# Will this change to a Trainium2 kernel pass its check?

The kernel runs 3 model parts in a row (fastc, vitl, phimoe) on the 8 cores of one Trainium2 chip. It is written with Tile and Bass and kept as a source tree under src/, which a build step joins into one file. The check builds it, runs it in the instruction-level simulator with the race detector on, and compares the outputs with a reference. The source before the change passes.

## The change

~~~diff
--- a/src/fastc/config.py
+++ b/src/fastc/config.py
@@ -12,6 +12,9 @@
 SCALE = 0.125
 W_F1UP = Weight("w_f1up", "fastc_w_f1up", D, HID, "cols", 4)
 W_F1DOWN = Weight("w_f1down", "fastc_w_f1down", HID, D, "rows", 4)
+W_Q = Weight("w_q", "fastc_w_q", D, D)
+W_K = Weight("w_k", "fastc_w_k", D, D)
+W_V = Weight("w_v", "fastc_w_v", D, D)
 W_O = Weight("w_o", "fastc_w_o", D, D)
 W_PW1 = Weight("w_pw1", "fastc_w_pw1", D, 2 * D)
 W_PW2 = Weight("w_pw2", "fastc_w_pw2", D, D)
@@ -19,15 +22,6 @@
 W_F2DOWN = Weight("w_f2down", "fastc_w_f2down", HID, D, "rows", 4)
 FFN1 = dict(tag="f1", gain="g_f1", bias="b_f1", up=W_F1UP, b_up="b_f1up", down=W_F1DOWN, b_down="b_f1down", n=WIN)
 FFN2 = dict(tag="f2", gain="g_f2", bias="b_f2", up=W_F2UP, b_up="b_f2up", down=W_F2DOWN, n=OUT)
-EARLY = [("g_f1", 4), ("b_f1", 4), ("b_f1up", 16), ("b_f1down", 4), ("g_a", 4), ("b_a", 4), ("b_qk", 1)]
+EARLY = [("g_f1", 4), ("b_f1", 4), ("b_f1up", 16), ("b_f1down", 4), ("g_a", 4), ("b_a", 4), ("b_qk", 8)]
 LATE = [("b_o", 4), ("g_c", 4), ("b_c", 4), ("b_pw1", 8), ("taps", 36), ("g_dw", 4), ("b_dw", 4), ("b_pw2", 4), ("g_f2", 4), ("b_f2", 4), ("b_f2up", 16)]
-ALL8 = ("core_a", "core_b", "hbm")
-SHARDS = {
-    "fastc_w_q": (None, ALL8),
-    "fastc_w_k": (None, ALL8),
-    "fastc_w_v": (None, ALL8),
-    "fastc_b_q": (ALL8,),
-    "fastc_b_k": (ALL8,),
-    "fastc_b_v": (ALL8,),
-}
 
--- a/src/fastc/ffn.py
+++ b/src/fastc/ffn.py
@@ -25,7 +25,7 @@
     half, xh = k.tile("half_b"), k.tile("xh")
     for m in range(c.CH):
         nc.vector.tensor_scalar(half[:, m : m + 1], k.col(f["b_down"], m), 0.5, None, OP.mult)
-        nc.gpsimd.tensor_scalar(xh[:, m, :], x[:, m, :], half[:, m : m + 1], None, OP.add)
+        nc.vector.tensor_scalar(xh[:, m, :], x[:, m, :], half[:, m : m + 1], None, OP.add)
     ps = [banks.next() for _ in range(c.CH)]
     for j in range(c.HID // 128):
         for m in range(c.CH):
--- a/src/fastc/load.py
+++ b/src/fastc/load.py
@@ -20,7 +20,7 @@
     ])
 def vectors(k, group, names, engine):
     get = lambda n: [(0, 0, params.whole(k.src(f"fastc_{n}")))]
-    row = lambda n, col: (0, col, k.src(f"fastc_{n}").rearrange("(o p) -> o p", o=1))
+    row = lambda n, col: (0, col, k.src(f"fastc_{n}").rearrange("(h d) -> h d", d=c.HEAD))
     special = {"b_qk": [row("b_q", 0), row("b_k", c.HEAD)], "taps": [(0, 0, k.src("fastc_taps").rearrange("j (c p) -> (j c) p", p=128))]}
     params.load(k, group, names, {n: special[n] if n in special else get(n) for n, _ in names}, engine)
 def rows(k):
@@ -31,14 +31,11 @@
 def early_weights(k):
     c.W_F1UP.load(k, range(2, 4))
     c.W_F1DOWN.load(k)
-    w = k.tile("w_qkv")
-    parts = [(w[:, :, i * 64 : i * 64 + 64], k.src(f"fastc_w_{n}").rearrange("(c p) n -> p c n", p=128)) for i, n in enumerate("qkv")]
-    k.stream.load([w], parts)
-def middle_weights(k):
-    for weight in (c.W_O, c.W_PW1, c.W_PW2, c.W_F2UP):
+    for weight in (c.W_V, c.W_Q, c.W_K):
         weight.load(k)
-def last_weights(k):
-    c.W_F2DOWN.load(k)
+def late_weights(k):
+    for weight in (c.W_O, c.W_PW1, c.W_PW2, c.W_F2UP, c.W_F2DOWN):
+        weight.load(k)
 def turn_window(k, ring):
     nc, tok, x0 = k.nc, k.tile("x_tok"), k.tile("x0")
     n = c.HALF
--- a/src/fastc/plan.py
+++ b/src/fastc/plan.py
@@ -14,19 +14,22 @@
         Buf("h_f1", wide(c.WIN), BF16, "f1", "f1"),
         Buf("hid_f1", [P, c.HID // P, c.WIN], BF16, "f1", "f1"),
         Buf("h_own", wide(c.OWN), BF16, "qkv", "qkv"),
-        Buf("h_all", [P, 8, c.CH, c.OWN], BF16, "start", "qkv"),
-        Buf("h_a", [P, c.CH, c.FIRST_B], BF16, "qkv", "qkv"),
-        Buf("cos_n", [P, 2, 10, 32], BF16, "start", "qkv"),
-        Buf("cos_r", [P, 2, 10, 4, 32], BF16, "qkv", "qkv"),
-        Buf("cos_t", [P, 2, 8, c.OWN], BF16, "qkv", "qkv"),
-        Buf("swap", [P, P], BF16, "qkv", "qkv"),
+        Buf("cos_n", [P, 2, 2, 32], BF16, "start", "qkv"),
+        Buf("cos_r", [P, 2, 2, 4, 32], BF16, "f1", "qkv"),
+        Buf("cos_t", [P, 2, c.OWN], BF16, "f1", "qkv"),
+        Buf("swap", [P, P], BF16, "f1", "qkv"),
+        Buf("w_qk", [P, c.CH, 8, P], BF16, "f1", "qkv"),
         Buf("qk", [P, 8, c.OWN], BF16, "qkv", "qkv"),
         Buf("qk_c", [P, 3, c.OWN], BF16, "qkv", "qkv"),
         Buf("qk_s", [P, 3, c.OWN], BF16, "qkv", "qkv"),
+        Buf("qk_own", [P, 8, c.OWN], BF16, "qkv", "attn"),
+        Buf("v_own_b", [P, c.D], BF16, "qkv", "attn"),
+        Buf("v_own_a", [c.A, c.D], BF16, "qkv", "attn"),
+        Buf("v_got_a", [c.A, 8, c.HEAD], BF16, "f1", "attn"),
         Buf("q_aug", [P, c.TOKENS], BF16, "f1", "attn"),
         Buf("k_aug", [P, c.TOKENS], BF16, "f1", "attn"),
         Buf("v_ext", [P, 10, c.HEAD + 1], BF16, "f1", "attn"),
-        Buf("bv_row", [P, c.HEAD], BF16, "start", "qkv"),
+        Buf("bv_row", [P, c.D], BF16, "start", "qkv"),
         Buf("mix_nat", [P, 1408], BF16, "f1", "mix"),
         Buf("mix_win", [P, 8, c.WIN], BF16, "mix", "mix"),
         Buf("mix_got", [P, 9, c.WIN], BF16, "start", "mix"),
@@ -49,10 +52,9 @@
         Buf("y0_a", [c.A, c.D], BF16, "leave", "v_mix"),
         Buf("y0_all_b", [P, 8, c.D], BF16, "leave", "v_mix"),
         Buf("y0_all_a", [c.A, 8, c.D], BF16, "leave", "v_mix"),
-        Buf("w_qkv", [P, c.CH, 192], BF16, "start", "qkv"),
     ]
-    for w, last in ((c.W_F1UP, "f1"), (c.W_F1DOWN, "f1"), (c.W_O, "mix"), (c.W_PW1, "conv"), (c.W_PW2, "conv"), (c.W_F2UP, "f2"), (c.W_F2DOWN, "leave")):
-        out += weight_bufs(w, "attn" if w is c.W_F2DOWN else "start", last, BF16)
+    for w, last in ((c.W_F1UP, "f1"), (c.W_F1DOWN, "f1"), (c.W_Q, "qkv"), (c.W_K, "qkv"), (c.W_V, "qkv"), (c.W_O, "mix"), (c.W_PW1, "conv"), (c.W_PW2, "conv"), (c.W_F2UP, "f2"), (c.W_F2DOWN, "leave")):
+        out += weight_bufs(w, "start" if last in ("f1", "qkv") else "attn", last, BF16)
     out += params.plan("early", c.EARLY, "start", "f1", "qkv") + params.plan("late", c.LATE, "start", "qkv", "f2")
     for tag, n, first, last in (("f1", c.WIN, "f1", "f1"), ("a", c.WIN, "qkv", "qkv"), ("c", c.WIN, "conv", "conv"), ("dw", c.OUT, "conv", "conv"), ("f2", c.OUT, "f2", "f2")):
         out += norm.plan(tag, c.CH, n, first, last)
--- a/src/fastc/qkv.py
+++ b/src/fastc/qkv.py
@@ -1,9 +1,9 @@
 from src.common import norm
-from src.common.consts import swap_halves
-from src.common.project import held_rows, held_weights
+from src.common.project import held_rows
 from src.common.types import ACT, OP, P
 from src.fastc import config as c
-CHUNKS = ((0, 3), (3, 6), (6, 8))
+GROUPS = ((0, 3), (3, 6), (6, 8))
+PARTS = (("b", c.A, c.B), ("a", 0, c.A))
 def constants(k):
     nc, q_aug, k_aug = k.nc, k.tile("q_aug"), k.tile("k_aug")
     nc.gpsimd.memset(q_aug[c.HEAD :, :], 0.0)
@@ -11,46 +11,55 @@
     nc.gpsimd.memset(k_aug[c.HEAD : c.HEAD + 1, :], 1.0)
     nc.gpsimd.memset(k.tile("v_ext")[:, :, c.HEAD : c.HEAD + 1], 1.0)
     nc.gpsimd.memset(k.tile("mix_nat")[:], 0.0)
-def spread(k, x, bank):
-    nc, own, al = k.nc, k.tile("h_own"), k.tile("h_all")
+def weights(k):
+    for at, w in ((0, c.W_Q), (c.HEAD, c.W_K)):
+        src = k.tile(f"{w.name}0")[:].rearrange("p c (h d) -> p c h d", d=c.HEAD)
+        k.nc.gpsimd.tensor_copy(k.tile("w_qk")[:, :, :, at : at + c.HEAD], src)
+def landing(k):
+    return [k.tile(n) for n in ("q_aug", "k_aug", "v_ext", "v_got_a")]
+def normed(k, x, bank):
+    nc, own = k.nc, k.tile("h_own")
     cen, rstd = norm.feature_norm(k, "a", x, bank, k.tile("mean512"))
     for at, src, n in ((0, c.HALO, c.A), (c.A, c.WIN_A + c.HALO, c.B)):
         r = rstd[:, src : src + n].unsqueeze(1).to_broadcast([P, c.CH, n])
         nc.vector.tensor_tensor(own[:, :, at : at + n], cen[:, :, src : src + n], r, OP.mult)
     for i in range(c.CH):
         nc.vector.tensor_scalar(own[:, i, :], own[:, i, :], k.col("g_a", i), k.col("b_a", i), OP.mult, OP.add)
-    k.exchange.everywhere(al[:], own[:], "R p c t -> S p R c t")
-def project(k, ring):
-    nc, al, w = k.nc, k.tile("h_all"), k.tile("w_qkv")
-    qk, qc, qs, table, swap = (k.tile(n) for n in ("qk", "qk_c", "qk_s", "cos_t", "swap"))
-    q_aug, k_aug, v = k.tile("q_aug"), k.tile("k_aug"), k.tile("v_ext")
-    swap_halves(k, swap, 32)
-    for lo, hi in CHUNKS:
-        n = (hi - lo) * c.OWN
-        view = lambda ps: ps[:, 0:n].rearrange("p (r t) -> p r t", t=c.OWN)
+def values(k, ring):
+    nc, own = k.nc, k.tile("h_own")
+    for part, at, n in PARTS:
         ps = ring.next()
-        first = held_weights(k, view(ps), w, lambda j: al[:, lo:hi, j, :], 0, 128)
-        lo or k.stream.gate(first)
-        nc.scalar.activation(qk[:, lo:hi, :], view(ps), ACT.Identity, bias=k.col("b_qk"))
+        held_rows(k, ps[0:n, :], lambda j: own[:, j, at : at + n], lambda j: c.W_V.at(k, j, 0, c.D), c.CH)
+        nc.vector.tensor_tensor(k.tile(f"v_own_{part}")[:], ps[0:n, :], k.tile("bv_row")[0:n, :], OP.add)
+def keys_and_queries(k, ring):
+    nc, own, w, table = k.nc, k.tile("h_own"), k.tile("w_qk"), k.tile("cos_t")
+    qk, qc, qs, out = (k.tile(n) for n in ("qk", "qk_c", "qk_s", "qk_own"))
+    for lo, hi in GROUPS:
+        n = hi - lo
+        view = lambda ps: ps[:, 0 : n * c.OWN].rearrange("p (r t) -> p r t", t=c.OWN)
+        ps = ring.next()
+        for h in range(lo, hi):
+            held_rows(k, view(ps)[:, h - lo, :], lambda j: w[:, j, h, :], lambda j: own[:, j, :], c.CH)
+        for h in range(lo, hi):
+            nc.scalar.activation(qk[:, h, :], view(ps)[:, h - lo, :], ACT.Identity, bias=k.col("b_qk", h))
         turned = ring.next()
-        nc.tensor.matmul(view(turned), lhsT=swap[:], rhs=qk[:, lo:hi, :], start=True, stop=True)
-        cut = lambda t: t[:, 0 : hi - lo, :]
-        nc.vector.tensor_tensor(cut(qc), qk[:, lo:hi, :], table[:, 0, lo:hi, :], OP.mult)
-        nc.vector.tensor_tensor(cut(qs), view(turned), table[:, 1, lo:hi, :], OP.mult)
-        for at, out in ((0, q_aug), (c.HEAD, k_aug)):
-            a, b = (t[at : at + c.HEAD, 0 : hi - lo, :] for t in (qc, qs))
-            for start, n_tok, own in ((0, c.A, slice(0, c.A)), (c.FIRST_B, c.B, slice(c.A, c.OWN))):
-                dst = out[0 : c.HEAD, start + n_tok * lo : start + n_tok * hi].rearrange("p (r t) -> p r t", t=n_tok)
-                nc.vector.tensor_tensor(dst, a[:, :, own], b[:, :, own], OP.add)
-    h_a = k.tile("h_a")
-    for j in range(c.CH):
-        nc.vector.tensor_copy(h_a[:, j, :].rearrange("p (r t) -> p r t", t=c.A), al[:, :, j, 0 : c.A])
-    bias = k.tile("bv_row")[:].unsqueeze(1).to_broadcast([P, 5, c.HEAD])
-    for b0 in (0, 5):
-        ps = ring.next()
-        for b in range(b0, b0 + 5):
-            at = (b - b0) * c.HEAD
-            tokens = lambda j: h_a[:, j, b * 128 : b * 128 + 128] if b < 2 else al[:, b - 2, j, c.A :]
-            held_rows(k, ps[:, at : at + c.HEAD], tokens, lambda j: w[:, j, 128:], c.CH)
-        nc.vector.tensor_tensor(v[:, b0 : b0 + 5, 0 : c.HEAD], ps[:, 0 : 5 * c.HEAD].rearrange("p (b d) -> p b d", d=c.HEAD), bias, OP.add)
+        nc.tensor.matmul(view(turned), lhsT=k.tile("swap")[:], rhs=qk[:, lo:hi, :], start=True, stop=True)
+        wide = lambda i: table[:, i, :].unsqueeze(1).to_broadcast([P, n, c.OWN])
+        nc.vector.tensor_tensor(qc[:, 0:n, :], qk[:, lo:hi, :], wide(0), OP.mult)
+        nc.vector.tensor_tensor(qs[:, 0:n, :], view(turned), wide(1), OP.mult)
+        nc.vector.tensor_tensor(out[:, lo:hi, :], qc[:, 0:n, :], qs[:, 0:n, :], OP.add)
+def send(k):
+    qk, v = k.tile("qk_own"), k.tile("v_ext")
+    heads = lambda t: t[:].rearrange("p (s d) -> p s d", d=c.HEAD)
+    pairs = [(v[:, 2:10, 0 : c.HEAD], heads(k.tile("v_own_b"))), (k.tile("v_got_a")[:], heads(k.tile("v_own_a")))]
+    for name, at in (("q_aug", 0), ("k_aug", c.HEAD)):
+        for part, first, n in PARTS:
+            start = c.FIRST_B if part == "b" else 0
+            dst = k.tile(name)[0 : c.HEAD, start : start + 8 * n].rearrange("p (r t) -> p r t", t=n)
+            pairs.append((dst, qk[at : at + c.HEAD, :, first : first + n]))
+    k.exchange.turn_over(pairs, "R p S t -> S p R t")
+def place(k):
+    v, got = k.tile("v_ext"), k.tile("v_got_a")
+    src = got[:].rearrange("p (b r) d -> p b r d", r=4)
+    return [k.nc.gpsimd.tensor_copy(v[r * c.A : r * c.A + c.A, 0:2, 0 : c.HEAD], src[:, :, r, :]) for r in range(4)][0]
 
--- a/src/fastc/rope.py
+++ b/src/fastc/rope.py
@@ -1,24 +1,29 @@
+from concourse import bass
+from src.common.consts import swap_halves
 from src.common.types import BF16, OP
 from src.fastc import config as c
 def load(k):
     nat = k.tile("cos_n")
-    copies = [(nat[:, i, :, :], k.src(f"fastc_{n}").rearrange("(b p) d -> p b d", p=128)) for i, n in enumerate(("cos", "sin"))]
+    pid = k.nc.sync.partition_id()
+    copies = []
+    for i, name in enumerate(("cos", "sin")):
+        src = k.src(f"fastc_{name}")
+        copies.append((nat[0 : c.A, i, 0, :], src[bass.ds(pid * c.A, c.A), :]))
+        copies.append((nat[:, i, 1, :], src[bass.ds(pid * c.B + c.FIRST_B, c.B), :]))
     k.stream.load([nat], copies)
-def make(k, ring):
-    nc, nat, rep, table = k.nc, k.tile("cos_n"), k.tile("cos_r"), k.tile("cos_t")
-    for g in range(4):
-        nc.gpsimd.tensor_copy(rep[:, 0, :, g, :], nat[:, 0, :, :])
-        nc.gpsimd.tensor_scalar(rep[:, 1, :, g, :], nat[:, 1, :, :], 1.0 if g % 2 else -1.0, None, OP.mult)
+def copies(k):
+    nc, nat, rep = k.nc, k.tile("cos_n"), k.tile("cos_r")
+    swap_halves(k, k.tile("swap"), 32)
+    for n, b in ((c.A, 0), (c.B, 1)):
+        for g in range(4):
+            nc.gpsimd.tensor_copy(rep[0:n, 0, b, g, :], nat[0:n, 0, b, :])
+            nc.gpsimd.tensor_scalar(rep[0:n, 1, b, g, :], nat[0:n, 1, b, :], 1.0 if g % 2 else -1.0, None, OP.mult)
+def turn(k, ring):
+    nc, rep, table = k.nc, k.tile("cos_r"), k.tile("cos_t")
+    ps = ring.next(BF16)
     for i in range(2):
-        for b0 in range(0, 10, 5):
-            ps = ring.next(BF16)
-            for b in range(b0, b0 + 5):
-                at = (b - b0) * 128
-                nc.tensor.transpose(ps[:, at : at + 128], rep[:, i, b, :, :].rearrange("p g d -> p (g d)"), k.tile("eye")[:])
-            for b in range(b0, b0 + 5):
-                at = (b - b0) * 128
-                if b < 2:
-                    nc.vector.tensor_copy(table[:, i, 4 * b : 4 * b + 4, 0 : c.A], ps[:, at : at + 128].rearrange("p (r a) -> p r a", a=c.A))
-                else:
-                    nc.vector.tensor_copy(table[:, i, b - 2, c.A :], ps[:, at : at + 128])
+        for b, n, at in ((0, c.A, 0), (1, c.B, c.A)):
+            out = ps[:, i * c.OWN + at : i * c.OWN + at + n]
+            nc.tensor.transpose(out, rep[0:n, i, b, :, :].rearrange("p g d -> p (g d)"), k.tile("eye")[0:n, 0:n])
+    nc.vector.tensor_copy(table[:].rearrange("p i t -> p (i t)"), ps[:, 0 : 2 * c.OWN])
 
--- a/src/main.py
+++ b/src/main.py
@@ -1,9 +1,8 @@
-from src.fastc import config as f_config
 from src.phimoe import config as p_config
 from src.schedule import run
 from src.vitl import config as v_config
 def input_shard_spec():
-    return {**f_config.SHARDS, **v_config.SHARDS, **p_config.SHARDS}
+    return {**v_config.SHARDS, **p_config.SHARDS}
 def tile_stack_fastc_vitl_phimoe_kernel(tc, ins, outs):
     run(tc, ins, outs)
 
--- a/src/schedule.py
+++ b/src/schedule.py
@@ -49,23 +49,27 @@
     f_load.rows(k)
     f_load.vectors(k, "late", f_config.LATE, k.nc.sync)
     f_conv.edges(k)
-    f_load.middle_weights(k)
     consts.make(k)
     f_load.turn_window(k, low)
     ar.enter("f1")
-    k.exchange.open(k.tile("h_all"))
+    k.exchange.open(*f_qkv.landing(k))
     f_qkv.constants(k)
+    f_rope.copies(k)
     hid = f_ffn.hidden(k, k.tile("x0"), f_config.FFN1, high, low, 2, lambda: turn(k, "early", high))
+    f_qkv.weights(k)
+    f_rope.turn(k, low)
     f_ffn.down(k, k.tile("x0"), k.tile("x1"), f_config.FFN1, hid, high)
     ar.enter("qkv")
-    f_qkv.spread(k, k.tile("x1"), high)
+    f_qkv.normed(k, k.tile("x1"), high)
+    f_qkv.values(k, low)
+    f_qkv.keys_and_queries(k, low)
+    f_qkv.send(k)
     turn(k, "late", low)
-    f_rope.make(k, low)
+    warm(k, 10, 3)
+    ar.enter("attn")
+    k.stream.gate(f_qkv.place(k))
     f_conv.diagonals(k)
-    warm(k, 20, 3)
-    f_qkv.project(k, high)
-    ar.enter("attn")
-    f_load.last_weights(k)
+    f_load.late_weights(k)
     v_load.first(k)
     k.exchange.open(k.tile("mix_got"))
     f_attend.run(k)
~~~

## Review

The diff reorders src/schedule.py, replaces the h_all gather by turn_over pairs into q_aug, k_aug, v_ext and v_got_a, and opens those four tiles before f_qkv.constants. This look, which follows from the schedule.py hunk, asks what order the unchanged source gives around stages, gates, exchanges and arenas.

~~~text
$ cat -n src/schedule.py | sed -n '1,80p'
1	from contextlib import ExitStack
2	from src.common import consts
3	from src.common.arena import Ring
4	from src.common.context import Ctx
5	from src.common.params import turn
6	from src.common.tables import LOGS, SILU, switch
7	from src.common.warm import warm
8	from src.fastc import attend as f_attend
9	from src.fastc import config as f_config
10	from src.fastc import conv as f_conv
11	from src.fastc import ffn as f_ffn
12	from src.fastc import leave as f_leave
13	from src.fastc import load as f_load
14	from src.fastc import mix as f_mix
15	from src.fastc import plan as f_plan
16	from src.fastc import qkv as f_qkv
17	from src.fastc import rope as f_rope
18	from src.phimoe import attend as p_attend
19	from src.phimoe import leave as p_leave
20	from src.phimoe import load as p_load
21	from src.phimoe import plan as p_plan
22	from src.phimoe import prepare as p_prepare
23	from src.phimoe import qkv as p_qkv
24	from src.vitl import attend as v_attend
25	from src.vitl import fold as v_fold
26	from src.vitl import leave as v_leave
27	from src.vitl import load as v_load
28	from src.vitl import mix as v_mix
29	from src.vitl import mlp as v_mlp
30	from src.vitl import plan as v_plan
31	from src.vitl import qkv as v_qkv
32	STAGES = ["start", "f1", "qkv", "attn", "mix", "conv", "f2", "leave", "v_in", "v_attn", "v_mix", "v_up", "v_down", "v_leave", "p_in", "p_attn", "p_out"]
33	def run(tc, ins, outs):
34	    with ExitStack() as stack:
35	        bufs = consts.plan("start", "p_out") + f_plan.bufs() + v_plan.bufs() + p_plan.bufs()
36	        k = Ctx(tc, ins, outs, stack, bufs, STAGES)
37	        with tc.manual_schedule():
38	            fastc(k)
39	            vitl(k)
40	            phimoe(k)
41	def fastc(k):
42	    ar = k.arena
43	    low, high, one = Ring(ar, [0, 1, 2, 3]), Ring(ar, [4, 5, 6, 7]), Ring(ar, [7])
44	    f_load.first_weights(k)
45	    f_load.window(k)
46	    f_load.vectors(k, "early", f_config.EARLY, k.nc.scalar)
47	    f_load.early_weights(k)
48	    f_rope.load(k)
49	    f_load.rows(k)
50	    f_load.vectors(k, "late", f_config.LATE, k.nc.sync)
51	    f_conv.edges(k)
52	    f_load.middle_weights(k)
53	    consts.make(k)
54	    f_load.turn_window(k, low)
55	    ar.enter("f1")
56	    k.exchange.open(k.tile("h_all"))
57	    f_qkv.constants(k)
58	    hid = f_ffn.hidden(k, k.tile("x0"), f_config.FFN1, high, low, 2, lambda: turn(k, "early", high))
59	    f_ffn.down(k, k.tile("x0"), k.tile("x1"), f_config.FFN1, hid, high)
60	    ar.enter("qkv")
61	    f_qkv.spread(k, k.tile("x1"), high)
62	    turn(k, "late", low)
63	    f_rope.make(k, low)
64	    f_conv.diagonals(k)
65	    warm(k, 20, 3)
66	    f_qkv.project(k, high)
67	    ar.enter("attn")
68	    f_load.last_weights(k)
69	    v_load.first(k)
70	    k.exchange.open(k.tile("mix_got"))
71	    f_attend.run(k)
72	    ar.enter("mix")
73	    f_mix.send(k)
74	    turn(k, "vitl", low)
75	    v_fold.run(k, high)
76	    warm(k, 8, 3)
77	    f_mix.project(k, k.tile("x1"), k.tile("x2"), low)
78	    ar.enter("conv")
79	    f_conv.gated(k, k.tile("x2"), high, low)
80	    v_load.second(k)
~~~

Alongside the schedule, the hunk of src/fastc/qkv.py calls k.exchange.turn_over where k.exchange.everywhere stood. This grep, which follows from that call and from k.exchange.open, asks where the exchange methods are defined, which other places call them, and where the stream gate is defined.

~~~text
$ grep -rnE 'exchange\.|def (open|turn_over|everywhere|gate|load)\b|stream\.gate|Exchange\(|Stream\(' src
src/vitl/mix.py:7:    k.exchange.turn_over([(got[:], k.tile("v_mix")[:])], "R p (S t) -> S p R t")
src/vitl/mix.py:19:        half or k.stream.gate(first)
src/vitl/qkv.py:20:    k.exchange.everywhere(al[:], own[:], "R p c t -> S p R c t")
src/vitl/qkv.py:29:            half or i or k.stream.gate(first)
src/schedule.py:56:    k.exchange.open(k.tile("h_all"))
src/schedule.py:70:    k.exchange.open(k.tile("mix_got"))
src/schedule.py:86:    k.exchange.open(k.tile("vx_all"))
src/schedule.py:103:    k.exchange.open(k.tile("v_got"))
src/schedule.py:133:    k.exchange.open(k.tile("p_all"))
src/common/params.py:10:def load(k, group, vectors, sources, engine=None):
src/common/stream.py:9:    def gate(self, inst):
src/common/stream.py:11:    def load(self, tiles, copies, engine=None):
src/common/stream.py:29:    def load(self, k, which=None):
src/common/exchange.py:6:    def open(self, *landing):
src/common/exchange.py:10:    def everywhere(self, out, src, pattern):
src/common/exchange.py:12:    def turn_over(self, pairs, pattern):
src/common/context.py:9:        self.flags, self.stream, self.exchange = Flags(tc), Stream(tc), Exchange(tc)
src/common/gather.py:3:    k.exchange.open(*[a for _, a in pairs])
src/common/gather.py:4:    k.exchange.send([(a[:], own) for own, a in pairs], repeat="R p f -> S p R f")
src/phimoe/leave.py:19:    k.exchange.everywhere(dst, k.tile("p_part")[:], "R b f -> S R b f")
src/build.py:158:def load(name):
src/fastc/mix.py:12:    k.exchange.turn_over(pairs, "R p S t -> S p R t")
src/fastc/mix.py:18:        m or k.stream.gate(first)
src/fastc/rope.py:3:def load(k):
src/fastc/qkv.py:22:    k.exchange.everywhere(al[:], own[:], "R p c t -> S p R c t")
src/fastc/qkv.py:33:        lo or k.stream.gate(first)
~~~

The schedule printed two opens, of h_all and mix_got, and no gate call, and the grep placed the exchange methods in src/common/exchange.py. This read, which follows from k.exchange.turn_over, asks what open makes ready, which semaphores and waits a send has, and in what order its pairs go.

~~~text
$ cat -n src/common/exchange.py | sed -n '1,60p'
1	from contextlib import ExitStack
2	from src.common.types import GROUPS
3	class Exchange:
4	    def __init__(self, tc):
5	        self.tc, self.stack, self.cc, self.landing = tc, None, None, []
6	    def open(self, *landing):
7	        assert self.cc is None
8	        self.stack, self.landing = ExitStack(), [t[:] for t in landing]
9	        self.cc = self.stack.enter_context(self.tc.collective(replica_groups=GROUPS, shared_outs=self.landing, sems=1))
10	    def everywhere(self, out, src, pattern):
11	        return self.send([(out, src)], repeat=pattern)
12	    def turn_over(self, pairs, pattern):
13	        return self.send(pairs, rearrange=pattern)
14	    def send(self, pairs, **how):
15	        (recv,) = self.cc.sems
16	        inc = sum(self.cc.remote_dma_broadcast_einops(out, src, remote_sem=recv, **how) for out, src in pairs)
17	        self.cc.wait_inc(recv, inc, acquire=self.landing)
18	        self.stack.close()
19	        self.cc = None
~~~

The grep placed gate and load of the weight stream in src/common/stream.py. This read, which follows from the gate on f_qkv.place and from late_weights, asks which engine issues the loads, what a gate adds to later loads and which slots they use.

~~~text
$ cat -n src/common/stream.py | sed -n '1,60p'
1	from concourse import mybir
2	from src.common.types import P
3	LANES = 12
4	SYNC = mybir.DependencyInfo(mybir.DependencyClass.Sync, mybir.DependencyReason.DATA)
5	class Stream:
6	    def __init__(self, tc):
7	        self.tc, self.nc, self.turn, self.after = tc, tc.nc, 0, None
8	        self.lanes = [tc.alloc_semaphore(f"stream{i}") for i in range(LANES)]
9	    def gate(self, inst):
10	        self.after = inst
11	    def load(self, tiles, copies, engine=None):
12	        engine = engine or self.nc.sync
13	        lane = self.lanes[self.turn % LANES]
14	        self.turn += 1
15	        done = {}
16	        with self.tc.tile_critical(name=f"load_{tiles[0].tensor.name if hasattr(tiles[0], 'tensor') else self.turn}", done=done) as section:
17	            for dst, src in copies:
18	                engine.dma_start(dst, src).then_inc(lane, 16)
19	            done[(lane, 16 * len(copies))] = [t[:] for t in tiles]
20	        if self.after is not None:
21	            self.tc.add_manual_dep(section, self.after.ins.name, SYNC, reason="stream gate")
22	class Weight:
23	    def __init__(self, name, source, rows, cols, axis="cols", pieces=1, part=P):
24	        self.name, self.source, self.axis, self.pieces, self.part = name, source, axis, pieces, part
25	        self.chunks, self.cols = rows // part, cols
26	        self.step = (cols if axis == "cols" else self.chunks) // pieces
27	    def shape(self):
28	        return [self.part, self.chunks, self.step] if self.axis == "cols" else [self.part, self.step, self.cols]
29	    def load(self, k, which=None):
30	        src = k.src(self.source).rearrange("(c p) n -> p c n", p=self.part)
31	        for i in range(self.pieces) if which is None else which:
32	            at = slice(i * self.step, (i + 1) * self.step)
33	            tile = k.tile(f"{self.name}{i}")
34	            k.stream.load([tile], [(tile[:], src[:, :, at] if self.axis == "cols" else src[:, at, :])])
35	    def at(self, k, chunk, lo, hi):
36	        if self.axis == "cols":
37	            i = lo // self.step
38	            return k.tile(f"{self.name}{i}")[:, chunk, lo - i * self.step : hi - i * self.step]
39	        i = chunk // self.step
40	        return k.tile(f"{self.name}{i}")[:, chunk - i * self.step, lo:hi]
~~~

The diff moves many tiles in the bufs of src/fastc/plan.py to other stages and gives new sizes. This read, which follows from the names k.arena and ar.enter in src/schedule.py, asks how the arena places tiles, when it releases them, and how PSUM rings hand out banks.

~~~text
$ cat -n src/common/arena.py | sed -n '1,80p'
1	from typing import NamedTuple
2	from src.common.types import F32, P, PSUM, width_of
3	SBUF_BYTES = 206 * 1024
4	BANK_BYTES = 2048
5	BANKS = 8
6	class Buf(NamedTuple):
7	    name: str
8	    shape: list
9	    dtype: object
10	    first: str
11	    last: str
12	    @property
13	    def nbytes(self):
14	        cells = 1
15	        for n in self.shape[1:]:
16	            cells *= n
17	        return -(-cells * width_of(self.dtype) // 32) * 32
18	def weight_bufs(w, first, last, dtype):
19	    each = lambda s, i: s if isinstance(s, str) else s[i]
20	    return [Buf(f"{w.name}{i}", w.shape(), dtype, each(first, i), each(last, i)) for i in range(w.pieces)]
21	def layout(bufs, stages):
22	    at = {s: i for i, s in enumerate(stages)}
23	    placed, where = [], {}
24	    order = sorted(bufs, key=lambda b: -b.nbytes * (1 + at[b.last] - at[b.first]))
25	    for b in order:
26	        lo, hi = at[b.first], at[b.last]
27	        assert lo <= hi, b
28	        busy = sorted((o, o + n) for o, n, f, l in placed if f <= hi and lo <= l)
29	        off = 0
30	        for start, end in busy:
31	            if off + b.nbytes <= start:
32	                break
33	            off = max(off, end)
34	        assert off + b.nbytes <= SBUF_BYTES, f"no room for {b.name}: {off} + {b.nbytes}"
35	        assert b.name not in where, b.name
36	        placed.append((off, b.nbytes, lo, hi))
37	        where[b.name] = off
38	    return where
39	class Arena:
40	    def __init__(self, tc, stack, bufs, stages):
41	        self.bufs = {b.name: b for b in bufs}
42	        self.where = layout(bufs, stages)
43	        self.sbuf = stack.enter_context(tc.tile_pool(name="arena", bufs=1))
44	        self.psum = stack.enter_context(tc.tile_pool(name="banks", bufs=1, space=PSUM))
45	        self.live, self.order, self.now = {}, list(stages), 0
46	    def enter(self, stage):
47	        assert self.order.index(stage) >= self.now, stage
48	        self.now = self.order.index(stage)
49	    def tile(self, name):
50	        b = self.bufs[name]
51	        span = self.order.index(b.first), self.order.index(b.last)
52	        assert span[0] <= self.now <= span[1], f"{name} used in stage {self.order[self.now]}, planned {b.first} to {b.last}"
53	        if name not in self.live:
54	            self.live[name] = self.sbuf.tile(b.shape, b.dtype, name=name, tag=name, offset=self.where[name])
55	        return self.live[name]
56	    def banks(self, first, count=1, dtype=F32):
57	        cols = count * BANK_BYTES // width_of(dtype)
58	        tag = f"bank{first}x{count}{dtype}"
59	        return self.psum.tile([P, cols], dtype, name=tag.replace(".", "_"), tag=tag, offset=first * BANK_BYTES)
60	class Ring:
61	    def __init__(self, arena, firsts, width=1):
62	        self.arena, self.firsts, self.width, self.turn = arena, list(firsts), width, 0
63	    def next(self, dtype=F32):
64	        first = self.firsts[self.turn % len(self.firsts)]
65	        self.turn += 1
66	        return self.arena.banks(first, self.width, dtype)
~~~

The earlier read showed one receive semaphore per exchange, summed increments over the pairs and an acquire of the whole landing; the arena places tiles by stage span and relies on Tile for reuse. Open hazards: memsets after open into landing tiles, the summed count, entry ordering, reused bytes. This grep, from tc.collective in src/common/exchange.py, asks where the library defines it.

~~~text
$ grep -rnE 'def (collective|wait_inc|remote_dma_broadcast_einops|remote_dma_broadcast|tile_critical|add_manual_dep)|shared_outs|acquire=|class .*Collective' lib/concourse
(library or docs, not printed)
~~~

The grep pointed to collective at line 7088 of lib/concourse/kernels/custom_comms/integration.py, and to several library users that pass shared outputs and an acquire. This read, which follows from that line, asks what the entry of the collective waits for on the landing tiles, and what it says of local writes to them between entry and acquire.

~~~text
$ cat -n lib/concourse/kernels/custom_comms/integration.py | sed -n '7088,7167p'
(library or docs, not printed)
~~~

Those lines describe another function, a routed collective; they did not show entry or acquire rules of TileContext.collective, although they name it. The open points remain: local memsets between entry and acquire, the release of shared outputs, and the count. This grep, following that name, asks what docs/ says of shared_outs, acquire and local writes.

~~~text
$ grep -rnE 'shared_outs|wait_inc|TileCollectiveContext|remote_dma_broadcast_einops' docs
(library or docs, not printed)
~~~

The docs lines gave no rule on local memsets after entry. This grep, following TileCollectiveContext, asks in which library file and line that class and its entry are defined.

~~~text
$ grep -rnE 'class TileCollectiveContext|def (collective|wait_inc)\(|shared_outs: |landing.*(writ|memset)|memset.*(shared|landing)' lib/concourse
(library or docs, not printed)
~~~

The grep pointed to class TileCollectiveContext at line 603 of lib/concourse/tile.py, with shared_outs at 692, wait_inc at 727 and collective at 2266. This read, which follows from those lines, asks what the class says of local writes to a shared output between entry and receive wait.

~~~text
$ cat -n lib/concourse/tile.py | sed -n '603,682p'
(library or docs, not printed)
~~~

The class text said that a collective puts both its ready signal and its transfers on the Pool queue. It did not say how a local write after entry is ordered with the arrivals. This read, which follows from wait_inc at 727, asks that.

~~~text
$ cat -n lib/concourse/tile.py | sed -n '688,767p'
(library or docs, not printed)
~~~

By the wait_inc text, what a core reads or writes later in the buffers it names in acquire= is held until the peers' data has arrived, as are its later writes into an SBUF write block shared with those buffers; the lines read do not order a memset traced before the wait with the arrivals. This grep, following that phrase, asks how large a write block is.

~~~text
$ grep -rnE '[Ww]rite[ -_]block|read-modify-write|partial write|[Ss]hared? (an? )?(SBUF )?(block|granule)' docs
(library or docs, not printed)
~~~

The grep in docs/ did not give the size of an SBUF write block. The exchange opens before the column memset of v_ext, so a clash of that memset with remote rows in one write block stays open and weighs most. Also open, unread: the byte layout of src/fastc/plan.py, src/common/params.py, src/fastc/attend.py, and the numeric limit on increments. Does the check report a data race?

## Verdict

1. The change replaces the gather into h_all by six turn_over pairs that land in q_aug, k_aug, v_ext and v_got_a.
2. Before, src/schedule.py:56 opened h_all, while f_qkv.constants wrote other tiles. Now open names q_aug, k_aug and v_ext, and constants memsets them afterwards on gpsimd.
3. Exchange.open (src/common/exchange.py:6-9) passes the landing as shared_outs. The library text puts the ready signal on the Pool queue; nothing read holds a peer's write behind a memset that comes after that signal. Exchange.send (14-19) acquires the whole landing only at wait_inc, traced after the memsets. Nothing read orders these memsets with a peer's arrival.
4. In q_aug and k_aug the memsets start at partition 64 and the arrivals take the partitions below, so those bytes are disjoint. In v_ext the memset takes column 64 of all ten rows, and columns 0 to 63 of rows 2 to 9 arrive remotely. A row is 65 elements of 2 bytes, so the two writes are adjacent and likely share an SBUF write block. The block size was not found, so this stays open and weighs most.
5. Count: one semaphore, the increments summed over all pairs (16-17). No mixing was seen.
6. Gate: place likely follows the arrivals, and late loads follow the first copy of place; no cycle was seen.
7. The layout of src/fastc/plan.py and the vector loads were not read and stay open. The memset against the arrivals likely comes out as a data race.

Forecast: data race.

## The check

~~~text
tile_stack_fastc_vitl_phimoe.py: 43 modules, 1464 lines
E   concourse.bass_interp.WorkerRaceCondition: Worker process crashed during simulation: 1 (exit code 1), 2 (exit code 1), 3 (exit code 1), 4 (exit code 1), 5 (exit code 1), 6 (exit code 1), 7 (exit code 1), 8 (exit code 1)
E   Worker 1 raised bass_rust.RaceCondition: Multi-core race on v_ext_312: prior op issued by core 0, current op issued by core 3 (detected on core 0)
E   WRITE(v_ext_312) without proper synchronization with prior op WRITE(v_ext_312) which is core 0 Pool instruction #11, but this WRITE is only synchronized with core 0 Pool instructions through #5.
E   The two writes touch different bytes of one aligned 4-byte SBUF block, which the hardware read-modify-writes as a unit.
E   Prior Instruction I-320 :  PL Memset wait:S[Pool_88]>=5 out=[dt.bfloat16@v_ext_312_set+64:[[650, 128], [65, 10]]] mode=Const constant=16256  layer=timed_kernel
E   Current Instruction I-699 :  PL RemoteDMABroadcastHostgenTriggerAnt wait:S[monotonic_255]>=R[Pool_monotonic_255_cnt] out=[dt.bfloat16@v_ext_312_set+130:[[650, 128], [65, 8], [1, 64]]] in=[dt.bfloat16@v_own_b_628_set:[[512, 128], [1, 512]]] contiguous_bytes=128 remote_sem=113 remote_sem_name=collective_0_88 local_sem_update=SyncUpdate(sync_type='semaphore', id=138, ant_name='DMAHOSTGEN1_88', update_mode='sem-add-imm', update_value=16, update_reg=None) src_stride_d=128 src_stride_i=262144 src_stride_j=0 dst_stride_s=130 dst_stride_i=262144 dst_stride_j=0 dim_i=128 dim_j=1 dst_shared=False cce=0 cce_dtype=0 replica_group_size=8 port_peer_only=False  layer=timed_kernel
E   Prior WRITE AP: PhysicalAccessPattern(ap=[[650, 128], [65, 10]], offset=64, dtype=dt.bfloat16, dynamic_ap_info=None, memref='v_ext_312', memsetref='v_ext_312_set', shape_register=None, bass_ap=None)
E   Current WRITE AP: PhysicalAccessPattern(ap=[[650, 128], [1, 64]], offset=325, dtype=dt.bfloat16, dynamic_ap_info=None, memref='v_ext_312', memsetref='v_ext_312_set', shape_register=None, bass_ap=None)
E   Shadow view of prior WRITE:65
E   Shadow view of current WRITE:475
E   Prior Instruction Traceback:
E     File "test_sim_stack_fastc_vitl_phimoe.py", line 1161, in test_tile_stack_fastc_vitl_phimoe
E       _rtest()
E     File "test_sim_stack_fastc_vitl_phimoe.py", line 867, in test_tile_stack_fastc_vitl_phimoe
E       _ret = tile_stack_fastc_vitl_phimoe_kernel(tc, ins, outs)
E     File "src/main.py:7, in tile_stack_fastc_vitl_phimoe_kernel
E       schedule__run(tc, ins, outs)
E     File "src/schedule.py:38, in schedule__run
E       schedule__fastc(k)
E     File "src/schedule.py:56, in schedule__fastc
E       fastc_qkv__constants(k)
E     File "src/fastc/qkv.py:12, in fastc_qkv__constants
E       nc.gpsimd.memset(k.tile("v_ext")[:, :, fastc_config__HEAD : fastc_config__HEAD + 1], 1.0)
E   Current Instruction Traceback:
E     File "test_sim_stack_fastc_vitl_phimoe.py", line 1161, in test_tile_stack_fastc_vitl_phimoe
E       _rtest()
E     File "test_sim_stack_fastc_vitl_phimoe.py", line 867, in test_tile_stack_fastc_vitl_phimoe
E       _ret = tile_stack_fastc_vitl_phimoe_kernel(tc, ins, outs)
E     File "src/main.py:7, in tile_stack_fastc_vitl_phimoe_kernel
E       schedule__run(tc, ins, outs)
E     File "src/schedule.py:38, in schedule__run
E       schedule__fastc(k)
E     File "src/schedule.py:66, in schedule__fastc
E       fastc_qkv__send(k)
E     File "src/fastc/qkv.py:60, in fastc_qkv__send
E       k.exchange.turn_over(pairs, "R p S t -> S p R t")
E     File "src/common/exchange.py:13, in turn_over
E       return self.send(pairs, rearrange=pattern)
E     File "src/common/exchange.py:16, in send
E       inc = sum(self.cc.remote_dma_broadcast_einops(out, src, remote_sem=recv, **how) for out, src in pairs)
...
E       trigger = self.tc.nc.gpsimd.remote_dma_broadcast_einops(
E     File "concourse/bass.py", line 830, in remote_dma_broadcast_einops
E   (The other workers' errors are in this exception's `raised`, and on stderr.)
1 failed
~~~

## Finding the cause

The check confirmed a data race: the constants memset of v_ext column 64 and the arriving rows share aligned 4-byte blocks, with the ready signal ahead of the memset. This read, which follows from the traceback lines 56 and 66 of src/schedule.py, asks whether constants can stand ahead of open within stage f1 in the changed source.

~~~text
$ cat -n src/schedule.py | sed -n '41,78p'
41	def fastc(k):
42	    ar = k.arena
43	    low, high, one = Ring(ar, [0, 1, 2, 3]), Ring(ar, [4, 5, 6, 7]), Ring(ar, [7])
44	    f_load.first_weights(k)
45	    f_load.window(k)
46	    f_load.vectors(k, "early", f_config.EARLY, k.nc.scalar)
47	    f_load.early_weights(k)
48	    f_rope.load(k)
49	    f_load.rows(k)
50	    f_load.vectors(k, "late", f_config.LATE, k.nc.sync)
51	    f_conv.edges(k)
52	    consts.make(k)
53	    f_load.turn_window(k, low)
54	    ar.enter("f1")
55	    k.exchange.open(*f_qkv.landing(k))
56	    f_qkv.constants(k)
57	    f_rope.copies(k)
58	    hid = f_ffn.hidden(k, k.tile("x0"), f_config.FFN1, high, low, 2, lambda: turn(k, "early", high))
59	    f_qkv.weights(k)
60	    f_rope.turn(k, low)
61	    f_ffn.down(k, k.tile("x0"), k.tile("x1"), f_config.FFN1, hid, high)
62	    ar.enter("qkv")
63	    f_qkv.normed(k, k.tile("x1"), high)
64	    f_qkv.values(k, low)
65	    f_qkv.keys_and_queries(k, low)
66	    f_qkv.send(k)
67	    turn(k, "late", low)
68	    warm(k, 10, 3)
69	    ar.enter("attn")
70	    k.stream.gate(f_qkv.place(k))
71	    f_conv.diagonals(k)
72	    f_load.late_weights(k)
73	    v_load.first(k)
74	    k.exchange.open(k.tile("mix_got"))
75	    f_attend.run(k)
76	    ar.enter("mix")
77	    f_mix.send(k)
78	    turn(k, "vitl", low)
~~~

The check's output shows the error of worker 1, shortened, and says that the other workers' errors are elsewhere. This grep, which follows from that output, asks whether check.log names any other tensor, or a second kind of race besides v_ext, that one patch would also have to cure.

~~~text
$ grep -rnE 'RaceCondition|Multi-core race|SemaphoreRace|without proper sync|aligned 4-byte|Prior Instruction I|Current Instruction I' check.log
31:bass_rust.RaceCondition: Multi-core race on v_ext_312: prior op issued by core 6, current op issued by core 3 (detected on core 6)
101:bass_rust.RaceCondition: Multi-core race on v_ext_312: prior op issued by core 4, current op issued by core 3 (detected on core 4)
171:bass_rust.RaceCondition: Multi-core race on v_ext_312: prior op issued by core 2, current op issued by core 3 (detected on core 2)
241:bass_rust.RaceCondition: Multi-core race on v_ext_312: prior op issued by core 3, current op issued by core 5 (detected on core 3)
311:bass_rust.RaceCondition: Multi-core race on v_ext_312: prior op issued by core 5, current op issued by core 3 (detected on core 5)
381:bass_rust.RaceCondition: Multi-core race on v_ext_312: prior op issued by core 7, current op issued by core 3 (detected on core 7)
452:bass_rust.RaceCondition: Multi-core race on v_ext_312: prior op issued by core 0, current op issued by core 3 (detected on core 0)
522:bass_rust.RaceCondition: Multi-core race on v_ext_312: prior op issued by core 1, current op issued by core 3 (detected on core 1)
(46 lines in all)
~~~

The class text read earlier left open which earlier work the ready signal waits for on shared outputs. This read, which follows from the earlier grep that pointed to collective at line 2266 of lib/concourse/tile.py, asks whether a memset traced ahead of open is completed before peers may write.

~~~text
$ cat -n lib/concourse/tile.py | sed -n '2266,2345p'
(library or docs, not printed)
~~~

Lines 55 and 56 show that constants can stand ahead of open in stage f1, and the check.log lines shown name v_ext alone, although the listing shows 8 of 46. The library lines showed collective passing shared_outs on to _collective_alloc, not which earlier work the ready signal waits for. Does the check pass once the column memset precedes the ready signal?

The message names two writes of v_ext in one aligned 4-byte block: the Memset I-320 of column 64 (src/fastc/qkv.py:12) and a peer's RemoteDMABroadcast I-699 from f_qkv.send. A row of v_ext is 65 two-byte elements, 130 bytes, so column 64 of row 4, element 324, at byte 648 shares its block with the first element of row 5, element 325, at byte 650, where the peer's write starts. The change set it off in src/schedule.py:55, where open now lists v_ext as a shared output, ahead of f_qkv.constants at line 56. The ready signal lets peers write before the memset: the memset is Pool instruction 11, and the peer's write is synchronized with Pool instructions through 5. The old open listed h_all, which constants does not write.

~~~diff
--- a/src/schedule.py
+++ b/src/schedule.py
@@ -52,8 +52,8 @@
     consts.make(k)
     f_load.turn_window(k, low)
     ar.enter("f1")
+    f_qkv.constants(k)
     k.exchange.open(*f_qkv.landing(k))
-    f_qkv.constants(k)
     f_rope.copies(k)
     hid = f_ffn.hidden(k, k.tile("x0"), f_config.FFN1, high, low, 2, lambda: turn(k, "early", high))
     f_qkv.weights(k)
~~~

The check likely passes. The memsets of q_aug, k_aug and v_ext are then traced ahead of open, which names these tiles as shared outputs, so each peer's write likely follows them. Two arriving rows of v_ext do not meet in one 4-byte block, because column 64 lies between them; the later copies of place follow the arrivals.

~~~text
tile_stack_fastc_vitl_phimoe.py: 43 modules, 1464 lines
Relative error of output 0 in the simulator: 3.958e-03
Relative error of output 1 in the simulator: 4.674e-03
Relative error of output 2 in the simulator: 5.963e-03
1 passed
~~~

The fix was run again with one part left out at a time (lines of the changed kernel):
- src/schedule.py:55: needed; without it: E   concourse.bass_interp.WorkerFailure: Worker process crashed during simulation: 1 (exit code 1), 2 (exit code 1), 3 (exit code 1), 5 (exit code 1), 6 (exit code 1), 7 (exit code 1), 8 (exit code 1)
- src/schedule.py:56: needed; without it: E   concourse.bass_interp.WorkerRaceCondition: Worker process crashed during simulation: 1 (exit code 1), 2 (exit code 1), 3 (exit code 1), 4 (exit code 1), 5 (exit code 1), 7 (exit code 1), 8 (exit c

## Why

In the changed src/schedule.py, open at line 55 listed v_ext, and f_qkv.constants at line 56 then set its column 64 with a Pool memset. The race detector named core 0's memset, Pool instruction 11, against core 3's write from f_qkv.send, synchronized only with core 0's Pool instructions through 5. That write starts at element 325, beside column 64 of the preceding row, element 324; bytes 648 to 651 form one aligned 4-byte block. Calling constants before open instead passed; calling it on both sides raised a race condition again. The patch moved all memsets of constants together, so the runs do not isolate the one of v_ext; the race message names it.

In these runs constants, with its v_ext memset, failed when it followed an open that listed v_ext, and held when it only preceded that open or, as originally, followed an open that listed only h_all.

Read before the verdict: src/schedule.py:1-80, src/common/exchange.py:1-60, src/common/stream.py:1-60, src/common/arena.py:1-80, lib/concourse/kernels/custom_comms/integration.py:7088-7167, lib/concourse/tile.py:603-682, lib/concourse/tile.py:688-767.
